# Will this change to a Trainium2 kernel pass its check?

The kernel runs 4 model parts in a row (falcon, t5enc, olmo, t5dec) on the 8 cores of one Trainium2 chip. It is written with Tile and Bass and kept as a source tree under src/, which a build step joins into one file. The check builds it, runs it in the instruction-level simulator with the race detector on, and compares the outputs with a reference. The source before the change passes.

## The change

~~~diff
--- a/src/common/products.py
+++ b/src/common/products.py
@@ -10,6 +10,9 @@
     return inst
 def onto_columns(w, x, m, ks=range(KD)):
     return ((w[:, k, m * P : (m + 1) * P], x[:, k, :]) for k in ks)
+def onto_every(w, x, n, j, ks=range(KD)):
+    w = w[:].rearrange("p k (q n) -> p k n q", n=n)
+    return ((w[:, k, j, :], x[:, k, :]) for k in ks)
 def onto_tokens(x, w, ks=range(KD)):
     return ((x[:, k, :], w[:, k, :]) for k in ks)
 def keep_warm(layer, bank, n):
--- a/src/olmo/layer.py
+++ b/src/olmo/layer.py
@@ -28,15 +28,16 @@
         self.sc, self.pr, self.pn, self.pts, self.x2ps, self.yn = {}, {}, {}, {}, {}, {}
         self.gu, self.fs, self.own_ss, self.gu_fresh, self.ys = {}, {}, {}, set(), []
     def load_first(self, behind):
+        self.stream(qkv_loads(self), behind=behind, in_flight=IN_FLIGHT, name="olmo_qkv")
+    def load_more(self, behind):
         self.stream(small_loads(self), together=True, name="olmo_small")
-        self.stream(qkv_loads(self), behind=behind, in_flight=IN_FLIGHT, name="olmo_qkv")
+        self.stream(o_load(self), behind=behind, name="olmo_o")
         make_matrices(self)
-    def load_more(self, behind):
-        self.stream(o_load(self), behind=behind, name="olmo_o")
     @contextmanager
-    def exchange(self):
+    def exchange(self, also, slots):
         landing_tiles(self)
-        with self.block(SLOTS):
+        self.lands(*also)
+        with self.block(SLOTS + slots):
             name_slots(self.ex)
             yield
     def qkv(self, x):
@@ -64,8 +65,8 @@
         send_statistics(self, 6)
         project(self, v[0], "w_v", 0, range(4, KD))
         evacuate(self, "act", self.v[0][:], v[0][:])
-    def attention(self):
-        self.keep_warm(4, 0)
+    def attention(self, fill):
+        fill(0, 7)
         qk_scales(self, 6)
         self.gate_up = gate_up_loads(self)
         self.stream(self.gate_up[:GATE_UP_EARLY], behind=self.ex.arrived["ssq"], name="olmo_gate_up")
@@ -105,19 +106,22 @@
         probs_T(self, 1, (4, 5))
         mix_heads(self, 1, (6, 7))
         make_late_matrices(self)
-    def output_projection(self):
+    def output_projection(self, fill):
         x_part(self, 0, (0, 1, 2, 3))
-        self.keep_warm(11, 7)
+        fill(1, 6)
         o_project(self, 0, (4, 5))
-        self.keep_warm(3, 6)
+        self.keep_warm(3, 7)
         o_project(self, 1, (4, 5))
+        x_part(self, 1, (6, 7))
+        fill(2, 5)
         loads = [*self.gate_up[GATE_UP_EARLY:], *down_loads(self)]
         self.stream(loads, behind=self.ex.arrived["y0"], in_flight=IN_FLIGHT, name="olmo_down")
-        x_part(self, 1, (6, 7, 4, 5))
-        keep_warm_in(self, self.x2ps[1, 0][:], 14)
+        x_part(self, 1, (4,), first=2)
+        keep_warm_in(self, self.x2ps[1, 0][:], 3)
     def hidden(self, load_next):
         y_norm(self, 0)
         y_parts(self, 0)
+        x_part(self, 1, (5,), first=3)
         early, late = range(0, 4), range(4, 8)
         gate_up_open(self, early)
         gate_up(self, early, range(0, 2), slice(0, P))
--- a/src/olmo/oproj.py
+++ b/src/olmo/oproj.py
@@ -19,8 +19,8 @@
         times(s, yb[:, d], ps[1 - c][:], s.ga[:, d])
     s.ys.append(ys)
     s.ex.gather(f"y{i}", s.y_all[i][:], ys[:], **COLUMNS)
-def x_part(s, i, banks):
-    for q, b in enumerate(banks):
+def x_part(s, i, banks, first=0):
+    for q, b in enumerate(banks, first):
         ps = s.x2ps[i, q] = s.bank(b, [P, 4, P], F32, "x2")
         cuts = [divmod(4 * q + j, 2) for j in range(4)]
         blocks = [s.x[i][:, r * CW + h : (r + 1) * CW : 2] for r, h in cuts]
--- a/src/olmo/plan.py
+++ b/src/olmo/plan.py
@@ -13,16 +13,17 @@
     "y_all0": 48, "y_all1": 52.0625, "y_own0": 56.125, "y_own1": 56.65625, "ssq_all": 57.1875,
     "xT": 58, **{f"{name}{i}": 66 + 4 * i + n for n, name in enumerate(TABLES) for i in range(NT)},
     "wd0": 58, "wd1": 66, "wd2": 172, "wd3": 180,
-    "grow": 87, "gm8": 88.5, "ang4": 89, "comb": 90, "rep8": 90.53125, "sel4": 90.78125,
-    "wo": 96, "late": 96, "sums": 100,
-    **{f"w{name}{n}": 104 + 8 * n + 4 * j for n in range(6) for j, name in enumerate("gu")}, "wg6": 152, "wu6": 76,
+    "grow": 76, "gm8": 77.5, "ang4": 78, "comb": 79, "rep8": 79.53125, "sel4": 79.78125,
+    "wo": 86, "late": 96, "sums": 100,
+    **{f"w{name}{n}": at + 4 * j for n, at in enumerate((116, 124, 132, 140, 96, 104)) for j, name in enumerate("gu")},
+    "wg6": 148, "wu6": 156,
 }
 SHELVES = ((0, 20), (74, 76))
 PLAN = Plan(PLACES, SHELVES)
 BEHIND = {"y0": "ssq", "part0": "mix0", "part1": "mix1", "x": "ssq", ("rows", 1): "y1"}
 SLOTS = 7
 IN_FLIGHT = 4
-GATE_UP_EARLY = 2
+GATE_UP_EARLY = 6
 def name_slots(ex):
     for name in ("ssq", "mix0", "mix1", "y1"):
         ex.slot(name)
--- a/src/schedule.py
+++ b/src/schedule.py
@@ -6,6 +6,7 @@
 from src.t5dec.layer import Decoder
 from src.t5enc.config import input_shard_spec as spec_t5enc
 from src.t5enc.layer import Encoder
+from src.t5enc.plan import LATE_SLOTS
 LAYERS = {
     "falcon": (Falcon, spec_falcon),
     "t5enc": (Encoder, spec_t5enc),
@@ -32,13 +33,15 @@
             t5enc.attention()
         with stage("t5enc.feed_forward"):
             x = t5enc.feed_forward(load_next=olmo.load_first, load_more=olmo.load_more)
-    with olmo.exchange():
+    late_rows = lambda n, bank: t5enc.late_rows(olmo.ex, n, bank)
+    with olmo.exchange(t5enc.late_landings(), LATE_SLOTS):
         with stage("olmo.qkv"):
             olmo.qkv(x)
         with stage("olmo.attention"):
-            olmo.attention()
+            olmo.attention(late_rows)
         with stage("olmo.output_projection"):
-            olmo.output_projection()
+            olmo.output_projection(late_rows)
+        t5enc.store_late_rows()
         with stage("olmo.hidden"):
             olmo.hidden(load_next=t5dec.load_first)
         with stage("olmo.down_product"):
--- a/src/t5dec/plan.py
+++ b/src/t5dec/plan.py
@@ -11,7 +11,7 @@
     **{f"{name}{n}": 177.5 + 0.5 * (3 * n + i) for n in range(5) for i, name in enumerate(("gs", "gl", "us"))},
     **{f"mem{n}": 136 + 4 * n for n in range(OWN_TILES)}, "wg2": 136, "wu2": 141, "wg3": 146, "wu3": 151,
     **{f"wd{n}": 156 + 2.5 * n for n in range(4)},
-    "g_a_row": 160, "g_c_row": 84, "g_m_row": 84.5,
+    "g_a_row": 76, "g_c_row": 84, "g_m_row": 84.5,
     "mix1_all": 0, "u1_all": 4, "mix2_all": 8, "u2_all": 12, "outg": 16, "hid_all": 74,
     "kT": 28, "hT": 40, "v": 44,
 }
--- a/src/t5enc/config.py
+++ b/src/t5enc/config.py
@@ -32,6 +32,7 @@
     A8 M3 A9 N4 P10 Y3 P11 X1 M4 A10 A11 F0.0 N5 O2 O3 M5
 """
 FEED_FORWARD = """
-    F0.1 X2 F0.2 F0.3 X3 O4 O5 X4 F0.4 X5 I0 G1 G2 G3 D0 D1 W0 G4 W1 G5 L0 D2 W2 D3 D4 W3 D5 W4 L1 W5
+    F0.1 X2 F0.2 F0.3 X3 O4 O5 X4 F0.4 X5 I0 G1 G2 G3 D0 D1 W0 L0 G4 W1 G5 L1 D2 W2 D3 W3
 """
+LATE_ROWS = ((4, 0, 256), (5, 0, 128), (5, 128, 256))
 
--- a/src/t5enc/ffn.py
+++ b/src/t5enc/ffn.py
@@ -2,16 +2,17 @@
 from src.common.handover import rows_to_owners
 from src.common.hw import CW, P, tokens
 from src.common.order import let_sync_see
-from src.common.products import accumulate, evacuate, gelu, onto_tokens, times, times_rows
+from src.common.products import accumulate, evacuate, gelu, onto_every, onto_tokens, times, times_rows
 from src.common.sections import gated_section
 from src.t5enc.config import HANDED, NF, NT
 from src.t5enc.oproj import ffn_columns
-from src.t5enc.plan import N_GU, hid_view, mix_view, out_view, slots, ssq_group, xy_view
+from src.t5enc.plan import LATE, N_GU, N_OUT, hid_view, mix_view, out_view, slots, ssq_group, xy_view
 from src.t5enc.qkv import two_halves
 def hidden_products(e, i, j, bank):
     xy, halves = slots(xy_view(e, i)), two_halves(bank)
-    e.project(halves[:, 0:1], e.w_g, xy, (j,))
-    return e.project(halves[:, 1:2], e.w_u, xy, (j,))
+    for n, w in enumerate((e.w_g, e.w_u)):
+        last = e.products(halves[:, n, :], onto_every(w, xy, NF, j))
+    return last
 def scale_hidden(e, i, j, bank):
     return times_rows(e, two_halves(e.gu[j % N_GU]), two_halves(bank), e.rb2[i % 2][:])
 def gelu_tile(e, j):
@@ -47,10 +48,8 @@
     e.spread("hid", i, hid_view(e, i), e.hid[i % N_GU][:])
     e.nc.gpsimd.nop()
     e.ex.covered(e.arrive("hid", i, [hid_view(e, i)]), ("hid", i))
-def down(e, i, lo, hi):
-    if i >= HANDED + 2 and lo == 0:
-        e.ex.settle("rows")
-    bank = e.next_bank()
+def down(e, i, lo, hi, bank=None):
+    bank = bank or e.next_bank()
     for m in range(lo // P, hi // P):
         residual = [(e.xyraw[:, m, tokens(i)], e.consts.ident[:])]
         e.products(bank[:, tokens(m)], residual, first=m == lo // P, last=False, skip_group_check=True)
@@ -59,21 +58,23 @@
         e, bank[:, lo:hi], hidden, first=False, each=lambda product: e.ex.covered(product, ("hid", i)),
         skip_group_check=True,
     )
-    evacuate(e, "act", e.outp[i % 2][:, lo:hi], bank[:, lo:hi])
-def send_out(e, i, lo, hi):
-    src = e.outp[i % 2][:, lo:hi]
+    evacuate(e, "act", e.outp[i % N_OUT][:, lo:hi], bank[:, lo:hi])
+def send_out(e, i, lo, hi, ex=None):
+    src = e.outp[i % N_OUT][:, lo:hi]
     if i < HANDED:
         e.spread("out", i, out_view(e, i)[:, :, lo:hi], src)
         rows_to_owners(e.ex, ("own", i), e.own_rows[:, i, :], src)
         return
-    e.ex.to_rank0(("rows", i), out_view(e, i), [(slice(lo, hi), src)], own=True, settle="rows", last=hi == CW)
+    ex = ex or e.ex
+    ex.to_rank0(("rows", i), out_view(e, i), [(slice(lo, hi), src)], own=True, settle="rows", last=hi == CW)
 def store_out(e, i):
     if i < HANDED:
         e.arrive("out", i, [out_view(e, i)], hold=True)
     e.store(e.out[i * P : (i + 1) * P, :], flat(out_view(e, i)))
     if i == NT - 1:
         return
-    seen = [hid_view(e, n) for n in ((i,) if i < NT - 2 else (i, i + 1))] + [out_view(e, i)]
+    seen = [] if i in LATE else [hid_view(e, i)]
+    seen.append(out_view(e, i))
     if i == 0:
         seen += [mix_view(e, n) for n in range(NT)] + [t[:] for t in (*e.xy, *e.ssq)]
     let_sync_see(e, seen, one_by_one=True)
--- a/src/t5enc/layer.py
+++ b/src/t5enc/layer.py
@@ -3,18 +3,18 @@
 from src.common.exchange import COLUMNS
 from src.common.handover import Handed, own_columns
 from src.common.hw import CW, F32, KD, P, tokens
-from src.common.order import reload_arithmetic, run
+from src.common.order import let_sync_see, reload_arithmetic, run
 from src.common.products import keep_warm
 from src.common.program import Layer
 from src.common.sections import GATED, Steps
 from src.common.softmax import exponents
 from src.t5enc.attention import attend, normalize, scores, send_mix, softmax, transpose_p
-from src.t5enc.config import ATTENTION, DH, FEED_FORWARD, HANDED, HAND_OVER, NF, NT, START
+from src.t5enc.config import ATTENTION, DH, FEED_FORWARD, HANDED, HAND_OVER, LATE_ROWS, NF, NT, START
 from src.t5enc.ffn import down, ffn_unit, ffn_up, send_hid, send_out, store_out
 from src.t5enc.oproj import ffn_columns, ffn_row, ffn_row_on_pool, ffn_stats, project_o, residual_t, send_xy
 from src.t5enc.plan import (
-    O_BANK, PLAN, PT_BANKS, RINGS, SCRATCH, SLOTS, S_BANKS, XT_O, attention_tiles, bias_loads, down_loads,
-    exchange_tiles, first_tiles, gain_loads, mix_view, out_view, qkv_loads, up_loads,
+    HID, LATE, O_BANK, PLAN, PT_BANKS, RINGS, SCRATCH, SLOTS, S_BANKS, ZONE, attention_tiles, bias_loads, down_loads,
+    exchange_tiles, first_tiles, gain_loads, hid_view, mix_view, out_view, qkv_loads, up_loads,
 )
 from src.t5enc.qkv import first_k, project_qk, project_v, row_broadcast, row_stats, scale_qk, transpose_x
 class Encoder(Layer):
@@ -44,7 +44,7 @@
         exchange_tiles(self)
         self._late_constants()
     def exchange(self):
-        self.lands(self.zone[:, 0 : XT_O // 2], self.scratch[:, SCRATCH // 2 - 16 :])
+        self.lands(self.late_zone[:, 0 : HID], self.zone[:, ZONE // 2 - 16 :], self.scratch[:, SCRATCH // 2 - 16 :])
         self.lands(*self.xy, *self.ssq, self.own_rows)
         return self.block(SLOTS)
     def attention(self):
@@ -62,6 +62,18 @@
         self.use_banks("feed_forward", banks)
         run(FEED_FORWARD, steps)
         return Handed([out_view(self, i) for i in range(HANDED)], own=self.own_rows)
+    def late_landings(self):
+        return [out_view(self, i) for i in LATE]
+    def late_rows(self, ex, n, bank):
+        i, lo, hi = LATE_ROWS[n]
+        with self.nc.named_scope("t5enc.late_rows"):
+            down(self, i, lo, hi, self.bank(bank))
+            send_out(self, i, lo, hi, ex)
+        if n == len(LATE_ROWS) - 1:
+            let_sync_see(self, [hid_view(self, i) for i in LATE], one_by_one=True)
+    def store_late_rows(self):
+        for i in LATE:
+            store_out(self, i)
     def _constants(self):
         nc = self.nc
         self.consts.make_late()
@@ -146,11 +158,10 @@
             else:
                 reload_arithmetic(self, self.colf[:, 0:1])
         def dn(i):
-            for cols in [(0, CW)] if i < NT - 1 else [(0, P), (P, CW)]:
-                down(self, i, *cols)
-                send_out(self, i, *cols)
+            down(self, i, 0, CW)
+            send_out(self, i, 0, CW)
         def load_down(_):
             self.stream(down_loads(self), behind=self.ex.arrived["xy", NT - 2], name="t5enc_down")
-        load = lambda n: self.load_next[n](self.ex.arrived["hid", NT - 1])
+        load = lambda n: self.load_next[n](self.ex.arrived["out", 0])
         return {"F": up, "G": unit, "D": dn, "W": lambda i: store_out(self, i), "L": load, "I": load_down}
 
--- a/src/t5enc/plan.py
+++ b/src/t5enc/plan.py
@@ -8,10 +8,11 @@
 N_GU = 3
 SSQ_GROUPS = ((0,), (1,), (2, 3), (4, 5))
 N_HID = 4
+N_OUT = 4
 PLACES = {
     **{f"xy{i}": 32 + 4 * i for i in range(NT)},
     "w_k": 92, "w_q": 100, "w_v": 108, "w_d": 96, "ssq_in0": 92, "ssq_in1": 92.5, "ssq_in2": 93, "ssq_in3": 94,
-    "zone": 116, "scratch": 164,
+    "zone": 116, "late_zone": 140.03125, "scratch": 164,
     "w_u": 0, "kt": 20, "qt": 23, "rb": 26, "xs": 29, "w_g": 56,
     **{f"bias{h}": 76 + 2.75 * h for h in range(HEADS)},
     "junk": 87, "mixq0": 87, "mixq1": 87.5, "mixt0": 88, "mixt1": 88.5,
@@ -19,26 +20,30 @@
     "w_o": 188, "v": 196, "xres": 199.0625, "own_rows": 204.5,
     **{f"gu{n}": 76 + 0.5 * n for n in range(N_GU)}, **{f"gl{n}": 77.5 + 0.25 * n for n in range(N_GU)},
     **{f"rb2_{n}": 78.25 + 0.5 * n for n in range(2)}, **{f"hid{n}": 79.25 + 1.25 * n for n in range(N_GU)},
-    **{f"outp{n}": 83 + 0.5 * n for n in range(2)}, **{f"sst{n}": 84 + 0.5 * n for n in range(2)},
+    "outp0": 83, "outp1": 83.5, "outp2": 85, "outp3": 85.5, **{f"sst{n}": 84 + 0.5 * n for n in range(2)},
 }
 SHELVES = ((202.0625, 204.5),)
 PLAN = Plan(PLACES, SHELVES)
 RINGS = dict(start=(3, 4, 5, 6, 7, 0, 1, 2), attention=(3,), hand_over=(4, 5, 6, 7, 3), feed_forward=range(8))
 PT_BANKS, O_BANK, S_BANKS = (0, 1), 2, (4, 6)
-ZONE, MIX_O, XT_O, HID_O, XYRAW_O = 48 * KB, 0, 8 * KB, (24 * KB, 34 * KB, 0, 10 * KB), 44 * KB
+ZONE, LATE_ZONE, HID, XYRAW_O = 24 * KB + 32, 23 * KB, 10 * KB, 20 * KB
 SN_O = OUT_O = 0
 PB_O = SN_O + N_SN * T * 4
 PT_O = PB_O + N_PB * T * 2
 SCRATCH = PT_O + N_PT * T * 2
-SLOTS = 4 * NT + len(SSQ_GROUPS) + HANDED + 1
+LATE = (NT - 2, NT - 1)
+SLOTS = 4 * NT - len(LATE) + len(SSQ_GROUPS) + HANDED + 1
+LATE_SLOTS = len(LATE) + 1
 def slots(landed):
     return flat(landed).rearrange("p (k t) -> p k t", t=P)
 def mix_view(e, i):
-    return view(e.zone, MIX_O + 4096 * i, [8, 2 * P])
+    zone, at = (e.late_zone, HID * i) if i < 2 else (e.zone, 4 * KB * (i - 2))
+    return view(zone, at, [8, 2 * P])
 def xy_view(e, i):
     return e.xy[i][:].rearrange("p (r c) -> p r c", r=8)
 def hid_view(e, i):
-    return view(e.zone, HID_O[i % N_HID], [8, NF * P])
+    late, n = i % N_HID < 2, i % 2
+    return view(e.late_zone if late else e.zone, HID * n, [8, NF * P])
 def out_view(e, i):
     return view(e.scratch, OUT_O + 4096 * i, [8, CW])
 def ssq_group(i):
@@ -52,9 +57,8 @@
     e.tile("g_a", [P, KD])
     e.tile("g_m", [P, 2])
 def attention_tiles(e):
-    e.tile("zone", [P, ZONE // 2])
-    e.tile("scratch", [P, SCRATCH // 2])
-    e.xt, e.xyraw = view(e.zone, XT_O, [KD, T]), view(e.zone, XYRAW_O, [2, T])
+    e.make(dict(zone=[ZONE // 2], late_zone=[LATE_ZONE // 2], scratch=[SCRATCH // 2]))
+    e.xt, e.xyraw = view(e.zone, 0, [KD, T]), view(e.late_zone, XYRAW_O, [2, T])
     e.bias = e.numbered("bias", HEADS, [P, STRIP])
     e.make(dict(
         junk=[D], xs=[NT, CW], qt=[2, T], kt=[2, T], v=[NT, HEADS, DH + 1], xres=[2, T], w_o=[KD, CW], w_g=[KD, FC],
@@ -74,7 +78,7 @@
     e.tile("w_d", [P, 8 * NF, CW])
     e.gu, e.gl = e.numbered("gu", N_GU, [P, 2 * P]), e.numbered("gl", N_GU, [P, P])
     e.rb2 = e.numbered("rb2_", 2, [P, P], F32)
-    e.hid, e.outp = e.numbered("hid", N_GU, [P, NF * P]), e.numbered("outp", 2, [P, CW])
+    e.hid, e.outp = e.numbered("hid", N_GU, [P, NF * P]), e.numbered("outp", N_OUT, [P, CW])
     e.sst = e.numbered("sst", 2, [P, 8 * 32])
     e.tile("own_rows", [P, HANDED, CW])
 def gain_loads(e):
@@ -93,5 +97,6 @@
             loads += in_cuts(t, by_tile(e.ins[name][:, :]), [cut])
     return loads
 def down_loads(e):
-    return in_cuts(e.w_d, by_tile(e.ins["w_down"][:, :]), ((0, 20), (20, 40)))
+    src, dst = e.ins["w_down"].rearrange("(r p j) n -> p r j n", p=P, j=NF), e.w_d[:].rearrange("p (r j) n -> p r j n", j=NF)
+    return [Load(e.w_d, src[:, lo : lo + 4], dst[:, lo : lo + 4]) for lo in (0, 4)]
 
~~~

## Review

The diff moves t5enc's last down-product rows into olmo's exchange block and splits the zone tile in two. The encoder's plan is the file in which the change shrinks zone, adds late_zone and adds places for outp. What are the old placements, sizes and views in src/t5enc/plan.py?

~~~text
$ cat -n src/t5enc/plan.py | sed -n '1,80p'
1	from concourse import bass
2	from src.common.arena import KB, Plan, flat, view
3	from src.common.hw import CW, D, F32, KD, P
4	from src.common.stream import Load, by_partition, by_tile, in_cuts
5	from src.t5enc.config import DH, FC, HANDED, HEADS, NB, NF, NT, STRIP, T
6	N_SN, N_PB, N_PT = 2, 4, 8
7	N_XY = 3
8	N_GU = 3
9	SSQ_GROUPS = ((0,), (1,), (2, 3), (4, 5))
10	N_HID = 4
11	PLACES = {
12	    **{f"xy{i}": 32 + 4 * i for i in range(NT)},
13	    "w_k": 92, "w_q": 100, "w_v": 108, "w_d": 96, "ssq_in0": 92, "ssq_in1": 92.5, "ssq_in2": 93, "ssq_in3": 94,
14	    "zone": 116, "scratch": 164,
15	    "w_u": 0, "kt": 20, "qt": 23, "rb": 26, "xs": 29, "w_g": 56,
16	    **{f"bias{h}": 76 + 2.75 * h for h in range(HEADS)},
17	    "junk": 87, "mixq0": 87, "mixq1": 87.5, "mixt0": 88, "mixt1": 88.5,
18	    "xyp0": 89, "xyp1": 89.5, "xyp2": 90, "sq0": 90.5, "sq1": 91, "sq2": 91.5,
19	    "w_o": 188, "v": 196, "xres": 199.0625, "own_rows": 204.5,
20	    **{f"gu{n}": 76 + 0.5 * n for n in range(N_GU)}, **{f"gl{n}": 77.5 + 0.25 * n for n in range(N_GU)},
21	    **{f"rb2_{n}": 78.25 + 0.5 * n for n in range(2)}, **{f"hid{n}": 79.25 + 1.25 * n for n in range(N_GU)},
22	    **{f"outp{n}": 83 + 0.5 * n for n in range(2)}, **{f"sst{n}": 84 + 0.5 * n for n in range(2)},
23	}
24	SHELVES = ((202.0625, 204.5),)
25	PLAN = Plan(PLACES, SHELVES)
26	RINGS = dict(start=(3, 4, 5, 6, 7, 0, 1, 2), attention=(3,), hand_over=(4, 5, 6, 7, 3), feed_forward=range(8))
27	PT_BANKS, O_BANK, S_BANKS = (0, 1), 2, (4, 6)
28	ZONE, MIX_O, XT_O, HID_O, XYRAW_O = 48 * KB, 0, 8 * KB, (24 * KB, 34 * KB, 0, 10 * KB), 44 * KB
29	SN_O = OUT_O = 0
30	PB_O = SN_O + N_SN * T * 4
31	PT_O = PB_O + N_PB * T * 2
32	SCRATCH = PT_O + N_PT * T * 2
33	SLOTS = 4 * NT + len(SSQ_GROUPS) + HANDED + 1
34	def slots(landed):
35	    return flat(landed).rearrange("p (k t) -> p k t", t=P)
36	def mix_view(e, i):
37	    return view(e.zone, MIX_O + 4096 * i, [8, 2 * P])
38	def xy_view(e, i):
39	    return e.xy[i][:].rearrange("p (r c) -> p r c", r=8)
40	def hid_view(e, i):
41	    return view(e.zone, HID_O[i % N_HID], [8, NF * P])
42	def out_view(e, i):
43	    return view(e.scratch, OUT_O + 4096 * i, [8, CW])
44	def ssq_group(i):
45	    return next(n for n, group in enumerate(SSQ_GROUPS) if i in group)
46	def ssq_view(e, i):
47	    n = ssq_group(i)
48	    view = e.ssq[n][:].rearrange("p (r k c) -> p r k c", r=8, c=32)
49	    return view[:, :, SSQ_GROUPS[n].index(i), :]
50	def first_tiles(e):
51	    e.w_qkv = e.tiles(("w_q", "w_k", "w_v"), [P, KD, CW])
52	    e.tile("g_a", [P, KD])
53	    e.tile("g_m", [P, 2])
54	def attention_tiles(e):
55	    e.tile("zone", [P, ZONE // 2])
56	    e.tile("scratch", [P, SCRATCH // 2])
57	    e.xt, e.xyraw = view(e.zone, XT_O, [KD, T]), view(e.zone, XYRAW_O, [2, T])
58	    e.bias = e.numbered("bias", HEADS, [P, STRIP])
59	    e.make(dict(
60	        junk=[D], xs=[NT, CW], qt=[2, T], kt=[2, T], v=[NT, HEADS, DH + 1], xres=[2, T], w_o=[KD, CW], w_g=[KD, FC],
61	        w_u=[KD, FC], flip=[P], split=[2 * NT], split2=[2 * NT],
62	    ))
63	    e.make(dict(
64	        rb=[T], colf=[32], rowf=[32], g_af=[KD], ssx=[NT], rstd=[NT], ssq2=[8 * NT], rstd2=[NT], nmax=[2 * 2 * NT],
65	        rinv=[NT * HEADS],
66	    ), F32)
67	    e.ssqcol = e.numbered("ssqcol", 2, [P, 32])
68	    e.ssqrow = [e.tile(f"ssqrow{n}", [P, 32 * len(group)]) for n, group in enumerate(SSQ_GROUPS)]
69	def exchange_tiles(e):
70	    e.xy = e.numbered("xy", NT, [P, 16 * P])
71	    e.ssq = [e.tile(f"ssq_in{n}", [P, 8 * 32 * len(group)]) for n, group in enumerate(SSQ_GROUPS)]
72	    e.mixq, e.mixt = e.numbered("mixq", 2, [P, CW]), e.numbered("mixt", 2, [P, 2 * P])
73	    e.xyp, e.sq = e.numbered("xyp", N_XY, [P, 2 * P]), e.numbered("sq", N_XY, [P, 2 * P])
74	    e.tile("w_d", [P, 8 * NF, CW])
75	    e.gu, e.gl = e.numbered("gu", N_GU, [P, 2 * P]), e.numbered("gl", N_GU, [P, P])
76	    e.rb2 = e.numbered("rb2_", 2, [P, P], F32)
77	    e.hid, e.outp = e.numbered("hid", N_GU, [P, NF * P]), e.numbered("outp", 2, [P, CW])
78	    e.sst = e.numbered("sst", 2, [P, 8 * 32])
79	    e.tile("own_rows", [P, HANDED, CW])
80	def gain_loads(e):
~~~

Open hazards: scratch sharing bytes with olmo tiles, hid2 landing on mix4. The layer base class stands in src/common/program.py. How do lands, block, bank and tile work?

~~~text
$ cat -n src/common/program.py | sed -n '1,75p'
1	from contextlib import contextmanager
2	from src.common import exchange, products
3	from src.common.arena import Arena, Room
4	from src.common.constants import Constants
5	from src.common.hw import BF, ENG, F32, P
6	from src.common.routes import CoreIds, on_rank0
7	from src.common.stream import Stream
8	class Program:
9	    def __init__(self, tc, sbuf, psum):
10	        self.tc, self.nc = tc, tc.nc
11	        self.arena = Arena(sbuf, psum)
12	        self.consts = Constants(tc.nc, self.arena)
13	        self.ids = CoreIds(tc.nc)
14	        self.stream = Stream(tc)
15	        self.blocks = 0
16	@contextmanager
17	def opened(tc):
18	    with (
19	        tc.sbuf_pool(name="arena", bufs=1) as sbuf,
20	        tc.psum_pool(name="banks", bufs=1) as psum,
21	        tc.manual_schedule(),
22	    ):
23	        program = Program(tc, sbuf, psum)
24	        yield program
25	        program.arena.close()
26	class Layer:
27	    def __init__(self, program, ins, out, plan):
28	        self.program, self.tc, self.nc = program, program.tc, program.nc
29	        self.ins, self.out, self.t, self.landings = ins, out, {}, []
30	        self.consts, self.ids, self.stream = program.consts, program.ids, program.stream
31	        self.room = Room(program.arena, plan)
32	    def __getattr__(self, name):
33	        try:
34	            return self.__dict__["t"][name]
35	        except KeyError:
36	            raise AttributeError(f"neither an attribute nor a tile: {name}") from None
37	    def tile(self, name, shape, dtype=BF, **where):
38	        self.t[name] = self.room.tile(name, shape, dtype, **where)
39	        return self.t[name]
40	    def tiles(self, names, shape, dtype=BF):
41	        return [self.tile(name, shape, dtype) for name in names]
42	    def numbered(self, name, n, shape, dtype=BF):
43	        return self.tiles([f"{name}{i}" for i in range(n)], shape, dtype)
44	    def make(self, shapes, dtype=BF):
45	        for name, shape in shapes.items():
46	            self.tile(name, [P, *shape], dtype)
47	    def lands(self, *tiles):
48	        self.landings += tiles
49	        return tiles[0] if len(tiles) == 1 else list(tiles)
50	    def bank(self, key, shape=(P, 512), dtype=F32, name=None):
51	        return self.room.bank(key, shape, dtype, name)
52	    covers = False
53	    ex = None
54	    def products(self, out, pairs, **how):
55	        return products.accumulate(self, out, pairs, each=self.ex.covered if self.covers and self.ex else None, **how)
56	    def project(self, out, w, x, columns=(0, 1), **how):
57	        for n, m in enumerate(columns):
58	            last = self.products(out[:, n, :], products.onto_columns(w, x, m), **how)
59	        return last
60	    def transpose(self, ps, out, blocks, split=(("dve", 0),)):
61	        products.transpose_out(self, ps, out, blocks, split)
62	    def keep_warm(self, n, bank):
63	        products.keep_warm(self, self.bank(bank, [P, 4, P], name="warm")[:], n)
64	    def scoped(self, tag, emit):
65	        def run(*args):
66	            with self.nc.named_scope(tag):
67	                return emit(*args)
68	        return run
69	    def store(self, dst, src):
70	        on_rank0(self.tc, (ENG.SP,), lambda: self.nc.sync.dma_start(out=dst, in_=src))
71	    @contextmanager
72	    def block(self, slots):
73	        landings, self.landings = self.landings, []
74	        with exchange.opened(self.program, slots, landings) as self.ex:
75	            yield
~~~

The plan of olmo holds the places of olmo that move, in src/olmo/plan.py. Which sizes do grow, wo, the gate and up tiles and the wd tiles have?

~~~text
$ cat -n src/olmo/plan.py | sed -n '1,80p'
1	from src.common.arena import Plan, flat
2	from src.common.constants import mark, zero_one
3	from src.common.hw import ALU, CW, D, F32, KD, N_CORES, P
4	from src.common.stream import Load, by_tile, weight
5	from src.olmo.config import F, FT, H, NT, T, YW
6	TABLES = ("ca_q", "sa_q", "ca_k", "sa_k")
7	PLACES = {
8	    "w_q0": 20, "w_q1": 24, "w_k0": 28, "w_k1": 188, "w_v0": 192, "w_v1": 196,
9	    "prob0": 20, "prob1": 21, "qh0": 23, "kh0": 23.5, "qh1": 24, "kh1": 24.5,
10	    "x2T": 20, **{f"hT{m}": 28 + m / 2 for m in range(FT)}, "yn0": 188, "yn1": 192,
11	    **{f"part{i}_{n}": 188 + 4 * i + n for i in range(NT) for n in range(4)},
12	    "mix_all0": 32, "mix_all1": 36, "part_all0": 40, **{f"part_all1_{n}": 44 + n for n in range(4)},
13	    "y_all0": 48, "y_all1": 52.0625, "y_own0": 56.125, "y_own1": 56.65625, "ssq_all": 57.1875,
14	    "xT": 58, **{f"{name}{i}": 66 + 4 * i + n for n, name in enumerate(TABLES) for i in range(NT)},
15	    "wd0": 58, "wd1": 66, "wd2": 172, "wd3": 180,
16	    "grow": 87, "gm8": 88.5, "ang4": 89, "comb": 90, "rep8": 90.53125, "sel4": 90.78125,
17	    "wo": 96, "late": 96, "sums": 100,
18	    **{f"w{name}{n}": 104 + 8 * n + 4 * j for n in range(6) for j, name in enumerate("gu")}, "wg6": 152, "wu6": 76,
19	}
20	SHELVES = ((0, 20), (74, 76))
21	PLAN = Plan(PLACES, SHELVES)
22	BEHIND = {"y0": "ssq", "part0": "mix0", "part1": "mix1", "x": "ssq", ("rows", 1): "y1"}
23	SLOTS = 7
24	IN_FLIGHT = 4
25	GATE_UP_EARLY = 2
26	def name_slots(ex):
27	    for name in ("ssq", "mix0", "mix1", "y1"):
28	        ex.slot(name)
29	    for name, before in BEHIND.items():
30	        ex.share(name, before)
31	def landing_tiles(s):
32	    s.lands(s.tile("ssq_all", [4 * N_CORES, P], F32))
33	    s.mix_all = s.lands(*s.numbered("mix_all", NT, [P, N_CORES, H, P]))
34	    s.y_all = s.lands(*s.numbered("y_all", NT, [P, N_CORES, YW], F32))
35	    s.y_own = s.lands(*s.numbered("y_own", NT, [P, YW], F32))
36	    s.lands(s.tile("part_all0", [P, N_CORES, CW]))
37	    s.part_all1 = s.lands(*s.numbered("part_all1_", 4, [P, 512]))
38	    s.x_next, s.rows1 = flat(s.mix_all[0]), flat(s.mix_all[1], keep=2)
39	def attention_tiles(s):
40	    s.make(dict(stat=[4], rsc=[4]), F32)
41	    s.make(dict(xT=[KD, T], qT=[H, T], kT=[H, T]))
42	    s.v, s.sm = s.numbered("v", NT, [P, CW]), s.numbered("sm", NT, [P, 8], F32)
43	    s.qr, s.kr = s.numbered("qr", NT, [P, CW], F32), s.numbered("kr", NT, [P, CW], F32)
44	def small_loads(s):
45	    ins = s.ins
46	    grow, ang = s.tile("grow", [1, 3, CW]), s.tile("ang4", [64, 2, 4, 64])
47	    rows = [Load(grow, ins[m][:].unsqueeze(0), grow[:, j, :]) for j, m in enumerate(("g_qn", "g_kn", "g_a2"))]
48	    rows.append(Load(s.tile("gm8", [8, CW]), ins["g_m2"].rearrange("(b c) -> b c", b=8)))
49	    angles = lambda m: ins[m].rearrange("(a b) e -> a b e", b=4)
50	    return rows + [Load(ang, angles(m), ang[:, j, :, :]) for j, m in enumerate(("cos", "sin"))]
51	def qkv_loads(s):
52	    s.w, loads = {}, []
53	    for m in ("w_q", "w_k", "w_v"):
54	        src, s.w[m] = s.ins[m].rearrange("(h p k) n -> h p k n", p=P, k=8), {}
55	        for h in range(2):
56	            t = s.tile(f"{m}{h}", [P, 8, CW])
57	            loads.append(Load(t, src[h]))
58	            s.w[m] |= {8 * h + k: t[:, k, :] for k in range(8)}
59	    return loads
60	def o_load(s):
61	    return [weight(s, "wo", [P, KD, CW], "w_o", by_tile)]
62	def gate_up_loads(s):
63	    s.wgu, s.wgu_tile, loads = {}, {}, []
64	    views = [s.ins[m].rearrange("(r p i) n -> p r i n", p=P, i=2) for m in ("w_gate", "w_up")]
65	    cuts = (0, 1, 2, 3, 4, 5, 6, 8)
66	    for lo, hi in zip(cuts, cuts[1:]):
67	        for j in range(2):
68	            t = s.tile(f"w{'gu'[j]}{lo}", [P, hi - lo, 2, F])
69	            loads.append(Load(t, views[j][:, lo:hi, :, :]))
70	            for r in range(lo, hi):
71	                s.wgu[j, r], s.wgu_tile[j, r] = t[:, r - lo, :, :], t
72	    return loads
73	def down_loads(s):
74	    s.wd = s.numbered("wd", 4, [P, 2, D])
75	    src = by_tile(s.ins["w_down"][:, :])
76	    return [Load(s.wd[q], src[:, 2 * q : 2 * q + 2, :]) for q in range(4)]
77	def make_matrices(s):
78	    zero_one(s, s.tile("comb", [64, 260]), base=3, pattern=[[-1, 260]], step=4)
79	    zero_one(s, s.tile("rep8", [8, P]), base=0, pattern=[[0, 16], [-1, 8]], step=1)
80	    each = [dict(base=-4 * r, pattern=[[-1, 4]], step=1) for r in range(N_CORES)]
~~~

Weight loads go through Stream in src/common/stream.py, which program.py imports. On which queue are the loads put?

~~~text
$ cat -n src/common/stream.py | sed -n '1,54p'
1	from src.common.hw import P
2	from src.common.order import hold_back
3	SEMS = 16
4	BUSY, FREE = 2048, 8192
5	class Load:
6	    def __init__(self, tile, src, out=None, queue="sync"):
7	        self.tile, self.src, self.out, self.queue = tile, src, tile[:] if out is None else out, queue
8	def by_partition(src):
9	    return src.rearrange("(p k) n -> p k n", p=P)
10	def by_tile(src):
11	    return src.rearrange("(k p) n -> p k n", p=P)
12	def weight(layer, name, shape, src, rows=by_partition, cut=None):
13	    whole = rows(layer.ins[src][:, :])
14	    return Load(layer.tile(name, shape), whole if cut is None else whole[:, cut, :])
15	def in_cuts(tile, src, cuts):
16	    return [Load(tile, src[:, lo:hi], tile[:, lo:hi]) for lo, hi in cuts]
17	def as_row(tile, src):
18	    return Load(tile, src.rearrange("(o c) -> o c", o=1))
19	def on_all(tile, src):
20	    return Load(tile, src.unsqueeze(0).broadcast_to((P, src.shape[0])))
21	class Section:
22	    def __init__(self, ins):
23	        self.ins = ins
24	class Stream:
25	    def __init__(self, tc):
26	        self.tc, self.nc, self.turn = tc, tc.nc, 0
27	        self.sems, self.seen = [tc.alloc_semaphore(f"stream{n}") for n in range(SEMS)], {}
28	    def _turns(self, loads, together):
29	        turns, count = [], {}
30	        for n in range(len(loads)):
31	            sem = self.sems[(self.turn + (0 if together else n)) % SEMS]
32	            count[sem.name] = count.get(sem.name, 0) + 16
33	            turns.append((sem, count[sem.name]))
34	        self.turn += 1 if together else len(loads)
35	        return [turns[-1]] * len(loads) if together else turns
36	    def __call__(self, loads, *, behind=None, in_flight=SEMS, desc=None, together=False, name="loads"):
37	        turns, done = self._turns(loads, together), {}
38	        for load, turn in zip(loads, turns):
39	            tile = load.tile.tensor.name
40	            assert self.seen.setdefault(tile, loads) is loads, f"{tile} is in two lists: its parts would load in turn"
41	            done.setdefault(turn, []).append(load.tile)
42	        with self.tc.tile_critical(done=done, name=name):
43	            section = self.tc.active_crit_inst
44	            for n, (load, (sem, _)) in enumerate(zip(loads, turns)):
45	                queue = getattr(self.nc, load.queue)
46	                if n >= in_flight and not together:
47	                    queue.wait_ge(*turns[n - in_flight])
48	                how = {} if desc is None else {"max_dma_last_dim": desc}
49	                queue.dma_start(out=load.out, in_=load.src, **how).then_inc(sem, 16)
50	        if behind is not None:
51	            hold_back(self.tc, section, behind, "leave the DMA engines to the exchange")
52	        return Section(section)
53	    def plain(self, queue, dst, src):
54	        return getattr(self.nc, queue).dma_start(dst, src)
~~~

stream.py lines 42 to 49 put each load of a section on its own load.queue, by default sync (line 6). plan.py of olmo keeps wd3 at 180, with 2*D values, and scratch is at 164, so out_view(4) starts at 164 + 16 = 180. Which rule do the docs give for a tile placed over one that is still used?

~~~text
$ grep -rnE 'overlap|release|offset=' docs
(library or docs, not printed)
~~~

The search pointed to docs/trainium-docs/programming-models/02-tile.md, lines 29 to 61, on tile offsets. What happens there when a tile is read after a tile over its bytes has been written?

~~~text
$ cat -n docs/trainium-docs/programming-models/02-tile.md | sed -n '26,100p'
(library or docs, not printed)
~~~

02-tile.md line 48 says of tiles placed with offset= that Tile holds back the first write of such a tile to the last use of every tile written before it on those bytes. The feed-forward steps stand in src/t5enc/layer.py. Which steps of the feed-forward wait on which arrivals?

~~~text
$ cat -n src/t5enc/layer.py | sed -n '98,155p'
98	            "V": lambda b: project_v(self, b)(),
99	        }
100	    def _attention_steps(self):
101	        def unit(u):
102	            scores(self, u)
103	            softmax(self, u)
104	        return {
105	            "S": unit,
106	            "P": lambda u: transpose_p(self, u),
107	            "A": lambda u: attend(self, u),
108	            "N": lambda i: normalize(self, i),
109	            "M": lambda i: send_mix(self, i),
110	            "H": lambda i: self.arrive("mix", i, [mix_view(self, i)], hold=True),
111	            "Y": lambda i: residual_t(self, i),
112	            "V": lambda b: project_v(self, b)(),
113	            "Q": lambda i: project_qk(self, 0, i)(),
114	            "O": lambda i: project_o(self, i),
115	            "X": lambda i: send_xy(self, i),
116	        }
117	    def _feed_forward_steps(self):
118	        later = [lambda: None]
119	        def up(i, j):
120	            if j == 0:
121	                ffn_columns(self, 0)
122	                ffn_stats(self, 0)
123	            activate, gate = ffn_up(self, i, j)
124	            if j == 0:
125	                ffn_row(self, 0)
126	            later.pop()()
127	            activate()
128	            later.append(gate)
129	            if j == 2:
130	                ffn_columns(self, 1)
131	                ffn_stats(self, 1)
132	            if j == NF - 1:
133	                later.pop()()
134	                send_hid(self, i)
135	        def unit(i):
136	            if i == 1:
137	                ffn_row(self, i)
138	            ffn_unit(self, i)
139	            if i + 1 < NT:
140	                ffn_stats(self, i + 1)
141	            if i == 2:
142	                self.arrive("xy", NT - 1, [self.xy[NT - 1]], hold=True)
143	            send_hid(self, i)
144	            if i + 1 < NT:
145	                ffn_row_on_pool(self, i + 1)
146	            else:
147	                reload_arithmetic(self, self.colf[:, 0:1])
148	        def dn(i):
149	            for cols in [(0, CW)] if i < NT - 1 else [(0, P), (P, CW)]:
150	                down(self, i, *cols)
151	                send_out(self, i, *cols)
152	        def load_down(_):
153	            self.stream(down_loads(self), behind=self.ex.arrived["xy", NT - 2], name="t5enc_down")
154	        load = lambda n: self.load_next[n](self.ex.arrived["hid", NT - 1])
155	        return {"F": up, "G": unit, "D": dn, "W": lambda i: store_out(self, i), "L": load, "I": load_down}
~~~

layer.py line 142 lets hid2 wait for xy5, so mix4 is read first. The helper src/common/order.py holds let_sync_see, which the late rows call. Which engine does it use?

~~~text
$ cat -n src/common/order.py | sed -n '1,25p'
1	from concourse import mybir
2	from src.common.hw import ALU
3	SYNC = mybir.DependencyInfo(mybir.DependencyClass.Sync, mybir.DependencyReason.DATA)
4	def run(script, steps):
5	    for step in script.split():
6	        steps[step[0]](*map(int, step[1:].split(".")))
7	def hold_back(tc, inst, behind, reason):
8	    tc.add_manual_dep(inst, behind.ins.name, SYNC, reason=reason)
9	def let_sync_see(layer, aps, one_by_one=False):
10	    sync = layer.nc.sync
11	    lowered = [sync.lower_ap(ap) for ap in aps]
12	    for some in [[ap] for ap in lowered] if one_by_one else [lowered]:
13	        sync.keepalive_nop(some)
14	def reload_arithmetic(layer, scratch):
15	    layer.nc.gpsimd.tensor_scalar(out=scratch, in0=scratch, scalar1=1.0, scalar2=None, op0=ALU.mult)
16	class Unread:
17	    def __init__(self, tc, tiles):
18	        self.tc, self.tiles = tc, [(tile, None) for tile in tiles]
19	    def write(self, emit):
20	        tile, writer = self.tiles.pop(0)
21	        one = emit(tile)
22	        if writer is not None:
23	            self.tc.declare_no_dep(one.ins, writer, reason="it is never read")
24	        self.tiles.append((tile, one.ins.name))
25	        return one
~~~

order.py lines 9 to 13 put a keepalive on sync. The section of stream.py is a tile_critical with done counts. Which lines of the Tile page describe the order under manual_schedule?

~~~text
$ grep -rnE 'tile_critical|manual_schedule|program order|Deadlock' docs/trainium-docs/programming-models
(library or docs, not printed)
~~~

The grep pointed to docs/trainium-docs/programming-models/02-tile.md, lines 184 to 206 for the written order, where line 206 speaks of a pool slot that an instruction needs and that only one written after it on its engine frees. Does the written order bind the sync queue, branches included?

~~~text
$ cat -n docs/trainium-docs/programming-models/02-tile.md | sed -n '182,215p'
(library or docs, not printed)
~~~

By 02-tile.md lines 184 to 206, each engine that a manual_schedule region lists, or every engine without engines=, issues in written order inside the region, branches included. Inside such a region the compile stops with a deadlock where a needed pool slot is freed only by an instruction written later on the same engine. The sizes decide whether out_view(4) and out_view(5) lie under wd2 or wd3. What are the values of T, NT, D and CW, and which engines does the manual schedule in src/ cover?

~~~text
$ grep -rnE '^(T|NT|D|CW|KD|H|F|FC|NF|HANDED|P|FT)\b.*=|^[A-Z, ]+ = .*(128|256|2048)|manual_schedule' src
src/common/stream.py:4:BUSY, FREE = 2048, 8192
src/common/routes.py:22:ARMS = 256
src/common/program.py:21:        tc.manual_schedule(),
src/common/hw.py:5:P = 128
src/common/hw.py:6:D = 2048
src/common/hw.py:7:KD = D // P
src/common/hw.py:9:CW = D // N_CORES
src/t5dec/config.py:2:T = 128
src/olmo/config.py:2:T = 256
src/olmo/config.py:3:NT = T // P
src/olmo/config.py:4:H = 2
src/olmo/config.py:5:E = 128
src/olmo/config.py:6:F = 1024
src/olmo/config.py:7:FT = F // P
src/falcon/config.py:2:T, FF = 1024, 8192
src/falcon/config.py:7:FC = HC * DH
src/falcon/config.py:12:HANDED = 3
src/t5enc/config.py:2:T, FF = 768, 5120
src/t5enc/config.py:3:NT = T // P
src/t5enc/config.py:5:FC = FF // N_CORES
src/t5enc/config.py:6:NF = FC // P
src/t5enc/config.py:10:HANDED = 2
~~~

program.py line 21 covers every engine. plan.py of olmo puts 8 KB wd2 at 172 and wd3 at 180, inside scratch at 164 to 188. The move of g_a_row to 76, banks 5 to 7 and the strided loads of w_d stay open, with less weight. Does the build stop on wd3, which needs bytes that a later SP store still reads?

## Verdict

1. The change moves the down products of tiles 4 and 5 into olmo's block. They read w_d and late_zone, land in scratch, and are stored after output_projection.
2. Before, the last scratch stores stood on SP in the encoder stage, ahead of olmo's down stream.
3. scratch spans 164 to 188 KB. out_view(4) starts at 164 + 16 = 180 and out_view(5) at 184, each 4 KB. olmo's wd3 stays at 180 with 2*2048*2 bytes = 8 KB and covers both; wd2 at 172 lies in scratch too.
4. olmo_down, with wd2 and wd3, is written on nc.sync before store_late_rows, whose nc.sync stores and keepalive use scratch. program.py line 21 fixes the order of every engine. By the Tile page, Tile holds back the first write of a tile placed with offset= to the last use of every tile written before it on those bytes, and inside a manual_schedule region the compile stops with a deadlock where a needed pool slot is freed only by an instruction written later on the same engine. The wd3 load waits for stores behind it on SP. This outweighs the rest.
5. hid2 and hid3 landing on mix4 and mix5 are closed by the held xy5 arrival, ffn unit 2. hid4 and hid5 follow the held arrivals of out 0 and out 1.
6. Open, with less weight: g_a_row at 76 and banks 5 to 7.

Forecast: deadlock.

## The check

~~~text
tile_stack_falcon_t5_olmo_t5dec_b.py: 49 modules, 3297 lines
E   concourse.bass_interp.DeadlockException: Deadlock detected!
E   Tile wd2_18687 (needed by I-24023, InstRemoteWaitInc from src/common/stream.py:42) is waiting for a slot of tag 'offset=176128 bytes=8192 bufs=1 align_bytes=32' of pool 'arena' (bufs=1); live tiles on the bytes of that tag's free slots: scratch_13125.
E   If tiles on the same bytes must be live at the same time, give one of them other bytes, for example with offset= or a larger ring window.
Core 0 deadlocked waiting for tile slot wd2_18687 (space=SB, bytes=1048576, tag=Some("offset=176128 bytes=8192 bufs=1 align_bytes=32_arena_95")) in I-24023
(cores stuck: [0]; every core's waits and its program are in check.log)
1 failed
~~~

## Finding the cause

The build stopped with wd2 waiting for a slot whose live tile is scratch, so the forecast deadlock is confirmed. check.log holds the chain of waits. Behind what is I-24023 parked?

~~~text
$ grep -rnE 'scratch_13125|I-24023|wd2_18687|wd3_' check.log
6:Core 0, ins I-24024, InstRemoteWaitInc from src/common/stream.py:42 deadlocked waiting for instruction I-24023, InstRemoteWaitInc from src/common/stream.py:42 to start in instruction I-24024
7:Core 0, ins I-24025, InstNoOp from src/common/stream.py:42 deadlocked waiting for instruction I-24023, InstRemoteWaitInc from src/common/stream.py:42 to start in instruction I-24025
9:Core 0, ins I-18690, BassTileCriticalSection from src/common/stream.py:42 deadlocked waiting for instruction I-24023, InstRemoteWaitInc from src/common/stream.py:42 to start in instruction I-18690
31:Core 0, ins I-18721, InstRemoteWaitInc from src/common/stream.py:42 deadlocked waiting for instruction I-24023, InstRemoteWaitInc from src/common/stream.py:42 to complete in instruction I-18721
1105:Core 0, ins I-19384, InstTensorCopy from src/common/products.py:50 deadlocked waiting for instruction I-24023, InstRemoteWaitInc from src/common/stream.py:42 to start in instruction I-19384
3294:Core 0, ins I-20411, InstTensorCopy from src/common/products.py:50 deadlocked waiting for instruction I-24023, InstRemoteWaitInc from src/common/stream.py:42 to start in instruction I-20411
15141:Core 0, ins I-23323, BassTilePoolBoundary (release boundary of pool arena) from src/common/program.py:19 deadlocked waiting for instruction I-24023, InstRemoteWaitInc from src/common/stream.py:42 to complete in instruction I-23323
23368:Core 0 deadlocked waiting for tile slot wd2_18687 (space=SB, bytes=1048576, tag=Some("offset=176128 bytes=8192 bufs=1 align_bytes=32_arena_95")) in instruction I-24023
41026:I-18708:  SP DMACopy no_sync_deps=[I-18707] out=[sym_ap(wd2_18687)] in=[sym_ap(olmo_w_down)] queue=qSPDynamicHW mode=Copy oob_is_err=True cce_op=AluOpType.bypass single_packet=False ant_dge_precooked=True  update:S[stream12]+=16 layer=timed_kernel/olmo.output_projection
41028:I-18710:  SP DMACopy no_sync_deps=[I-18709] out=[sym_ap(wd3_18688)] in=[sym_ap(olmo_w_down)] queue=qSPDynamicHW mode=Copy oob_is_err=True cce_op=AluOpType.bypass single_packet=False ant_dge_precooked=True  update:S[stream13]+=16 layer=timed_kernel/olmo.output_projection
41035:I-18732:  SP DMACopy deps=[I-17494,I-17642,I-17469,I-17667,I-14329,I-17746,I-17573,I-17721,I-17183,I-17548,I-17699,I-17674,I-14427,I-17501,I-17696,I-17627,I-17476,I-17649,I-17624,I-17728,I-17681,I-17656,I-17609,I-17606,I-17559,I-17534,I-17487,I-94,I-17591,I-14322,I-17566,I-17588,I-17739,I-17714,I-17519,I-17541,I-
41042:I-18733:  SP DMACopy deps=[I-17494,I-17642,I-17469,I-17667,I-14329,I-17746,I-17573,I-17721,I-17183,I-17548,I-17699,I-17674,I-14427,I-17501,I-17696,I-17627,I-17476,I-17649,I-17624,I-17728,I-17681,I-17656,I-17609,I-17606,I-17559,I-17534,I-17487,I-94,I-17591,I-14322,I-17566,I-17588,I-17739,I-17714,I-17519,I-17541,I-
[cut]
~~~

The same message names the section of stream.py line 42. The changed stage stands in src/olmo/layer.py. Where do the down loads, the late rows and the last reads of x stand now?

~~~text
$ cat -n src/olmo/layer.py | sed -n '104,142p'
104	        normalize(self, 1, 0)
105	        normalize(self, 1, 1)
106	        probs_T(self, 1, (4, 5))
107	        mix_heads(self, 1, (6, 7))
108	        make_late_matrices(self)
109	    def output_projection(self, fill):
110	        x_part(self, 0, (0, 1, 2, 3))
111	        fill(1, 6)
112	        o_project(self, 0, (4, 5))
113	        self.keep_warm(3, 7)
114	        o_project(self, 1, (4, 5))
115	        x_part(self, 1, (6, 7))
116	        fill(2, 5)
117	        loads = [*self.gate_up[GATE_UP_EARLY:], *down_loads(self)]
118	        self.stream(loads, behind=self.ex.arrived["y0"], in_flight=IN_FLIGHT, name="olmo_down")
119	        x_part(self, 1, (4,), first=2)
120	        keep_warm_in(self, self.x2ps[1, 0][:], 3)
121	    def hidden(self, load_next):
122	        y_norm(self, 0)
123	        y_parts(self, 0)
124	        x_part(self, 1, (5,), first=3)
125	        early, late = range(0, 4), range(4, 8)
126	        gate_up_open(self, early)
127	        gate_up(self, early, range(0, 2), slice(0, P))
128	        y_norm(self, 1)
129	        y_parts(self, 1)
130	        gate_up(self, early, range(0, 2), slice(P, T))
131	        gate_up_open(self, late)
132	        gate_up(self, late, range(0, 2))
133	        gate_up(self, range(0, 8), range(2, 14))
134	        load_next()
135	        self.nc.scalar.preload_act_table_set("silu_and_others")
136	        finish_hidden(self, range(14, KD))
137	        for i in range(NT):
138	            self.ex.broadcast("part0", self.y_own[i][:], self.ys[i][:], settle="part", **TO_OWNERS)
139	    def down_product(self, load_more):
140	        self.nc.scalar.preload_act_table_set("natural_log_exp_and_others")
141	        self.tile("late", [P, 4, CW], F32)
142	        self.part = [self.tiles([f"part{i}_{n}" for n in range(4)], [P, 512]) for i in range(NT)]
~~~

The position of the late stores decides the fix. Where do store_late_rows and the two stages around it stand in the changed src/schedule.py?

~~~text
$ grep -rnE 'late|hidden|output_projection' src/schedule.py
36:    late_rows = lambda n, bank: t5enc.late_rows(olmo.ex, n, bank)
37:    with olmo.exchange(t5enc.late_landings(), LATE_SLOTS):
41:            olmo.attention(late_rows)
42:        with stage("olmo.output_projection"):
43:            olmo.output_projection(late_rows)
44:        t5enc.store_late_rows()
45:        with stage("olmo.hidden"):
46:            olmo.hidden(load_next=t5dec.load_first)
~~~

check.log line 23368 shows I-24023 waiting for the slot of wd2. Lines 117 and 118 of src/olmo/layer.py write the load of wd2 before line 44 of src/schedule.py stores the late rows. Does the kernel pass when the down loads alone follow those stores?

The build parks I-24023, in the section of src/common/stream.py line 42, because wd2 needs bytes of scratch, which is still live. wd2 and wd3 lie at 172 and 180 KB inside scratch, 164 to 188 KB. src/olmo/layer.py lines 117 and 118 write the section with the down loads; src/schedule.py line 44, which the change added, writes store_late_rows after it, and that stores out_view(4) and out_view(5) from scratch on SP. SP keeps the written order, so the section waits for a last use that stands behind it. The patch leaves the remaining gate and up loads where they are and puts the down loads, in a section of their own, after the late stores, at the start of hidden. PE's last x_part, which reads scratch, does not wait for them.

~~~diff
--- a/src/olmo/layer.py
+++ b/src/olmo/layer.py
@@ -114,11 +114,12 @@
         o_project(self, 1, (4, 5))
         x_part(self, 1, (6, 7))
         fill(2, 5)
-        loads = [*self.gate_up[GATE_UP_EARLY:], *down_loads(self)]
-        self.stream(loads, behind=self.ex.arrived["y0"], in_flight=IN_FLIGHT, name="olmo_down")
+        loads = self.gate_up[GATE_UP_EARLY:]
+        self.stream(loads, behind=self.ex.arrived["y0"], in_flight=IN_FLIGHT, name="olmo_gate_up_late")
         x_part(self, 1, (4,), first=2)
         keep_warm_in(self, self.x2ps[1, 0][:], 3)
     def hidden(self, load_next):
+        self.stream(down_loads(self), behind=self.ex.arrived["y0"], in_flight=IN_FLIGHT, name="olmo_down")
         y_norm(self, 0)
         y_parts(self, 0)
         x_part(self, 1, (5,), first=3)
~~~

The build likely gets past the wait for wd2, since the late stores now precede the down loads on SP. The kernel likely passes; what remains open is g_a_row at 76 and the banks 5 to 7, which no printed line has closed.

~~~text
tile_stack_falcon_t5_olmo_t5dec_b.py: 49 modules, 3298 lines
Relative error of output 0 in the simulator: 4.741e-03
Relative error of output 1 in the simulator: 6.352e-03
Relative error of output 2 in the simulator: 7.200e-03
Relative error of output 3 in the simulator: 8.179e-03
1 passed
~~~

The fix was run again with one part left out at a time (lines of the changed kernel):
- src/olmo/layer.py:117: needed; without it: E   concourse.bass_interp.DeadlockException: Deadlock detected!
- src/olmo/layer.py:122: needed; without it: E   AttributeError: neither an attribute nor a tile: wd. Did you mean: 'w'?

## Why

Tile's scheduler stopped the build: I-24023, from the section at src/common/stream.py line 42, waited for wd2's slot while scratch was live on its bytes. wd2 and wd3 of olmo lie at 172 and 180 KB, inside scratch at 164 to 188 KB. The change wrote store_late_rows, whose sync stores read out_view(4) and out_view(5) of scratch, after the olmo_down section, whose loads are also on sync. The message names no store, but with the wd loads written after those stores, in a section of their own, the kernel passed. The runs separate neither wd2 from wd3 nor the move from the split of the section. In these versions, the build deadlocked where the last sync stores from scratch were written after the wd loads; the versions with those stores before the loads passed.

Read before the verdict: src/t5enc/plan.py:1-80, src/common/program.py:1-75, src/olmo/plan.py:1-80, src/common/stream.py:1-54, docs/trainium-docs/programming-models/02-tile.md:26-100, src/t5enc/layer.py:98-155, src/common/order.py:1-25, docs/trainium-docs/programming-models/02-tile.md:182-215.
